# Will this change to a Trainium2 kernel pass its check?

The kernel runs 4 model parts in a row (deberta, fastc, griffin, zamba) on the 8 cores of one Trainium2 chip. It is written with Tile and Bass and kept as a source tree under src/, which a build step joins into one file. The check builds it, runs it in the instruction-level simulator with the race detector on, and compares the outputs with a reference. The source before the change passes.

## The change

~~~diff
--- a/src/common/exchange.py
+++ b/src/common/exchange.py
@@ -1,6 +1,7 @@
 from concourse import mybir
 from concourse.libnrt import PhysicalAddress, get_dma_mask_from_physical, logical_to_physical_core_id
-from src.common.kit import CORES, GROUPS
+CORES = 8
+GROUPS = [list(range(CORES))]
 ROOT_ENGINES = 2
 def route_to_root(arm):
     rank = arm.logical % CORES
@@ -10,27 +11,28 @@
     first = rank * ROOT_ENGINES
     mask = sum(1 << usable[(first + i) % len(usable)] for i in range(ROOT_ENGINES))
     return rank, PhysicalAddress.from_phys(root), mask
-class Exchange:
-    def __init__(self, kit):
-        self.kit = kit
-    def send(self, dst, src, *, root=None, **pattern):
-        reducing = "reduce" in pattern
-        outs = [dst] + ([root.buf] if root else [])
-        with self.kit.tc.collective(replica_groups=GROUPS, shared_outs=outs, shared_ins=[src] if reducing else [], sems=len(outs)) as cc:
-            inc = cc.remote_dma_broadcast_einops(dst, src, remote_sem=cc.sems[0], **pattern)
-            cc.wait_inc(cc.sems[0], inc, acquire=[dst], acquire_for_writing=[src] if reducing else [])
-            if root:
-                self.deliver(cc, cc.sems[1], root)
-    def to_root(self, root):
-        with self.kit.tc.collective(replica_groups=GROUPS, shared_outs=[root.buf], sems=1) as cc:
-            self.deliver(cc, cc.sems[0], root)
-    def deliver(self, cc, sem, root):
+class Part:
+    def __init__(self, buf, place, src=None):
+        self.buf, self.place, self.src = buf, place, src
+class Window:
+    def __init__(self, kit, dsts, root=None):
+        self.kit, self.dsts, self.root = kit, dsts, root
+        outs = dsts + ([root.buf] if root else [])
+        self.block = kit.tc.collective(replica_groups=GROUPS, shared_outs=outs, sems=len(outs))
+        self.cc = self.block.__enter__()
+    def post(self, i, src, **pattern):
+        cc, dst = self.cc, self.dsts[i]
+        inc = cc.remote_dma_broadcast_einops(dst, src, remote_sem=cc.sems[i], **pattern)
+        cc.wait_inc(cc.sems[i], inc, acquire=[dst])
+        return self
+    def deliver(self, src):
+        cc, root, sem = self.cc, self.root, self.cc.sems[len(self.dsts)]
         for arm in self.kit.tc.SwitchCoreId([mybir.EngineType.Pool]):
             rank, pa, mask = route_to_root(arm)
-            cc.remote_dma(root.place(rank), root.src, remote_sem=sem, pid=pa.pnc, routing_id=pa.rid, dma_engine_mask=mask)
+            cc.remote_dma(root.place(rank), src, remote_sem=sem, pid=pa.pnc, routing_id=pa.rid, dma_engine_mask=mask)
             if rank == 0:
                 cc.wait_inc(sem, CORES * ROOT_ENGINES, acquire=[root.buf])
-class Part:
-    def __init__(self, buf, place, src):
-        self.buf, self.place, self.src = buf, place, src
+        return self
+    def close(self):
+        self.block.__exit__(None, None, None)
 
--- a/src/common/export.py
+++ b/src/common/export.py
@@ -1,13 +1,12 @@
-from src.common.exchange import Part
-def rows(k, index, src):
-    n, f = src.shape
-    buf = k.nc.dram_tensor(f"root_out{index}", [8 * n, f], src.dtype)[:, :]
-    return Part(buf, lambda r: buf[r * n : (r + 1) * n, :], src)
-def columns(k, index, src):
-    p, a, f = src.shape
-    buf = k.nc.dram_tensor(f"root_out{index}", [a * p, 8 * f], src.dtype)[:, :]
-    parts = buf.rearrange("(a p) f -> p a f", p=p)
-    return Part(buf, lambda r: parts[:, :, r * f : (r + 1) * f], src)
+from src.common.exchange import CORES, Part
+from src.common.kit import BF
+def rows(k, index, n, f):
+    buf = k.nc.dram_tensor(f"root_out{index}", [CORES * n, f], BF)[:, :]
+    return Part(buf, lambda r: buf[r * n : (r + 1) * n, :])
+def columns(k, index, a, f):
+    buf = k.nc.dram_tensor(f"root_out{index}", [a * 128, CORES * f], BF)[:, :]
+    parts = buf.rearrange("(a p) f -> p a f", p=128)
+    return Part(buf, lambda r: parts[:, :, r * f : (r + 1) * f])
 def store(k, index, part):
     k.nc.sync.dma_start(out=k.outs[index][:, :], in_=part.buf, cond=k.pid < 1)
 
--- a/src/common/fold.py
+++ b/src/common/fold.py
@@ -1,7 +1,7 @@
-from src.common.kit import ALU, F32
+from src.common.kit import AF, ALU, F32
 def fold(k, out, raw, gain, n_k):
     for kt in range(n_k):
         t = k.sb("fold_t", [128, raw.shape[2]], F32)
-        k.nc.gpsimd.tensor_scalar(out=t[:], in0=raw[:, n_k + kt, :], scalar1=gain(n_k + kt), scalar2=1.0, op0=ALU.mult, op1=ALU.mult)
+        k.nc.scalar.activation(out=t[:], in_=raw[:, n_k + kt, :], func=AF.Copy, scale=gain(n_k + kt))
         k.nc.vector.scalar_tensor_tensor(out=out[:, kt, :], in0=raw[:, kt, :], scalar=gain(kt), in1=t[:], op0=ALU.mult, op1=ALU.add)
 
--- a/src/common/kit.py
+++ b/src/common/kit.py
@@ -1,8 +1,7 @@
 from concourse import bass, mybir
+from src.common.exchange import CORES, Window
 BF, F32 = mybir.dt.bfloat16, mybir.dt.float32
 AF, ALU = mybir.ActivationFunctionType, mybir.AluOpType
-CORES = 8
-GROUPS = [list(range(CORES))]
 ds = bass.ds
 class Kit:
     def __init__(self, tc, ins, outs):
@@ -10,13 +9,17 @@
         self.ins = {n: h[tuple(slice(None) for _ in h.shape)] for n, h in ins.items()}
         self.t = {}
         self.pid = self.nc.partition_id()
-        self.arena = self.stream = self.exchange = self.consts = None
+        self.arena = self.stream = self.window = None
     def sb(self, name, shape, dtype=BF):
         tile = self.arena.sb(name, shape, dtype)
         self.t[name] = tile
         return tile
     def ps(self, bank, shape, dtype=F32):
         return self.arena.ps(bank, shape, dtype)
+    def open(self, *dsts, root=None):
+        if self.window:
+            self.window.close()
+        self.window = Window(self, list(dsts), root)
     def __getitem__(self, name):
         return self.t[name]
 
--- /dev/null
+++ b/src/common/reduce.py
@@ -0,0 +1,5 @@
+from src.common.exchange import CORES
+from src.common.matmul import accumulate
+def add_up(k, ps, got):
+    accumulate(k.nc, ps, [(k["ident"][:], got[:, r, :]) for r in range(CORES)])
+
--- a/src/common/rms.py
+++ b/src/common/rms.py
@@ -1,7 +1,7 @@
 from src.common.arena import Span
 from src.common.kit import AF, BF, F32
 def spans(prefix, n, first, last):
-    return [Span(f"{prefix}_sq", 2 * n, first, last, copies=2), Span(f"{prefix}_ss", 4 * n, first, last), Span(f"{prefix}_ss8", 4 * n, first, last),
+    return [Span(f"{prefix}_sq", 2 * n, first, last, copies=2), Span(f"{prefix}_ss", 4 * n, first, last), 
             Span(f"{prefix}_rms", 4 * n, first, last), Span(f"{prefix}_rb", 4 * n, first, last)]
 def own_squares(k, prefix, bank, tiles):
     n = tiles[0].shape[1]
@@ -13,10 +13,6 @@
     row = k.sb(f"{prefix}_ss", [1, n], F32)
     k.nc.vector.tensor_copy(out=row[:], in_=ps[:1])
     return row
-def gather(k, prefix, row, root=None):
-    every = k.sb(f"{prefix}_ss8", [8, row.shape[1]], F32)
-    k.exchange.send(every[:], row[:], repeat="R p t -> S (R p) t", root=root)
-    return every
 def spread(k, prefix, bank, every, count, eps):
     n = every.shape[1]
     ps = k.ps(bank, [128, n], F32)
--- a/src/deberta/attention.py
+++ b/src/deberta/attention.py
@@ -5,7 +5,8 @@
 def run(k):
     sc, tr, mx = Banks(k, [0, 2], 2), Banks(k, [4, 5]), Banks(k, [6, 7])
     ps, out = None, k.sb("d_mix", [128, 2, Q])
-    k.nc.gpsimd.memset(out[64:128, 1, :], 0.0)
+    k.nc.vector.memset(out[64:128, 1, :], 0.0)
+    k.open(k.sb("d_mixr", [128, 2, 8, RUN])[:])
     for h in range(HPC):
         at = 64 * (h % 2)
         q, key = k[f"d_q{h // 2}"][at : at + 64], k[f"d_k{h // 2}"][at : at + 64]
@@ -19,6 +20,5 @@
         if h > 0:
             n = 128 if h == 1 else 64
             k.nc.vector.tensor_copy(out=out[:n, h // 2, ::-1], in_=ps[:n])
-    got = k.sb("d_mixr", [128, 2, 8, RUN])
-    k.exchange.send(got[:], out[:], rearrange="R p h (S t) -> S p h R t")
+    k.window.post(0, out[:], rearrange="R p h (S t) -> S p h R t")
 
--- a/src/fastc/attention.py
+++ b/src/fastc/attention.py
@@ -7,6 +7,7 @@
     nc = k.nc
     sc, tr, mx = Banks(k, [0, 2], 2), Banks(k, [4, 5]), Banks(k, [6, 7])
     out = k.sb("f_mix", [64, 8, WIN])
+    k.open(k.sb("f_mixr", [64, 8, WIN])[:])
     for half in range(2):
         pT = k.sb("sm_pT", [128, softmax.KT, HALF], BF)
         for qt in range(3):
@@ -21,6 +22,5 @@
     for dst, src in (((slice(1, 8), left), (slice(0, 7), slice(OWN - EDGE, OWN))), ((0, left), (7, slice(OWN - EDGE, OWN))),
                      ((slice(0, 7), right), (slice(1, 8), slice(0, EDGE))), ((7, right), (0, slice(0, EDGE)))):
         nc.gpsimd.tensor_copy(out=out[(slice(None), *dst)], in_=out[(slice(None), *src)])
-    got = k.sb("f_mixr", [64, 8, WIN])
-    k.exchange.send(got[:], out[:].rearrange("p s t -> p (s t)"), rearrange="R p (S t) -> S p R t")
+    k.window.post(0, out[:].rearrange("p s t -> p (s t)"), rearrange="R p (S t) -> S p R t")
 
--- a/src/fastc/plan.py
+++ b/src/fastc/plan.py
@@ -10,10 +10,10 @@
         s("f_n", D * 2, "f.ffn1", "f.end", copies=2), s("f_hT", KD * WIN * 2, "f.ffn1", "f.end", copies=2),
         s("f_hid1", KF * OWN * 2, "f.ffn1"), s("f_hid2", KF * OWN * 2, "f.ffn2"),
         s("f_xb1", D * 4, "d.end", "f.ffn1"), s("f_x1", D * 4, "f.ffn1", "f.out"), s("f_x1b", D * 4, "f.qkv", "f.out"),
-        s("f_hall", KD * TOKENS * 2, "f.qkv"), s("f_edge", D * 4, "f.ffn1", "f.out"),
-        s("f_cs", 6 * 128 * 2, "d.in", "d.qkv", copies=2), s("f_C", TOKENS * 2, "d.qkv", "f.qkv"), s("f_S", TOKENS * 2, "d.qkv", "f.qkv"),
-        s("f_sign", 8, "d.in", "d.qkv"), s("f_mask", 40, "d.in", "f.conv"), s("f_side", 8, "d.in", "f.conv"),
-        s("f_perm", WIN * 2, "d.in", "f.conv"), s("f_diag", TAPS * KD * 256, "d.in", "f.conv"),
+        s("f_hall", KD * TOKENS * 2, "f.ffn1", "f.qkv"), s("f_edge", D * 4, "f.ffn1", "f.out"),
+        s("f_cs", 6 * 128 * 2, "d.in", "d.out", copies=2), s("f_C", TOKENS * 2, "d.out", "f.qkv"), s("f_S", TOKENS * 2, "d.out", "f.qkv"),
+        s("f_sign", 8, "d.in", "d.out"), s("f_mask", 40, "d.in", "f.conv"), s("f_side", 8, "d.in", "f.conv"),
+        s("f_perm", WIN * 2, "d.in", "f.conv"), s("f_diag", TAPS * KD * 256, "d.out", "f.conv"),
         s("f_rot", 384 * 4, "f.qkv", copies=4), s("f_qT", TOKENS * 2, "f.qkv", "f.attn"), s("f_kT", TOKENS * 2, "f.qkv", "f.attn"),
         s("f_va", 6 * HD * 2, "f.qkv", "f.attn"), s("f_mix", 8 * WIN * 2, "f.attn", "f.out"), s("f_mixr", 8 * WIN * 2, "f.attn", "f.out"),
         s("f_x2", D * 4, "f.out", "f.ffn2"), s("f_x2b", D * 4, "f.out", "f.ffn2"), s("f_sig", KD * WIN * 4, "f.conv"), s("f_uT", KD * WIN * 2, "f.conv"),
@@ -21,7 +21,7 @@
         s("f_x4", D * 4, "f.end"), s("f_n5", D * 4, "f.end", copies=2), s("y1", D * 2, "f.end", "g.in"), s("f_bv", HD * 2, "d.in", "f.qkv"),
     ]
     out += vectors.spans("f", {n: D for n in ADDS}, "d.in", "f.end")
-    out += Columns.spans("f_cols", 118, "d.in", "d.qkv", "f.end")
+    out += Columns.spans("f_cols", 118, "d.in", "d.out", "f.end")
     return out + softmax.spans("f.attn", "f.attn", 384) + norms.spans("f.ffn1", "f.end")
 def columns(ins):
     def v(name):
--- a/src/fastc/qkv.py
+++ b/src/fastc/qkv.py
@@ -4,22 +4,24 @@
 from src.common.matmul import accumulate
 from src.fastc.config import D, EDGE, EPS, HD, KD, OWN, TOKENS, WIN
 HALF = TOKENS // 2
+def expect(k, root):
+    k.t["f_edges"] = every = k.nc.dram_tensor("f_edges", [64, D], F32)
+    k.open(k.sb("f_hall", [128, KD, TOKENS])[:], every[:, :], root=root)
 def gather(k):
     nc, cols, x1 = k.nc, k["f_cols_"], k["f_x1"]
     n, hT = k.sb("f_n", [OWN, D]), k.sb("f_hT", [128, KD, OWN])
     mean, rstd = norms.layer_stats(k, x1[:OWN], EPS)
     norms.normalize(k, n[:], x1[:OWN], mean, rstd)
     norms.turn(k, Banks(k, [4, 5]), n[:], KD, norms.affine_evac(k, hT, lambda f: cols.at("g_a", f), lambda f: cols.at("b_a", f)))
-    hall = k.sb("f_hall", [128, KD, TOKENS])
-    k.exchange.send(hall[:], hT[:], repeat="R p k t -> S p k (R t)")
-def edges(k, root):
+    k.window.post(0, hT[:], repeat="R p k t -> S p k (R t)").deliver(k["y0"][:])
+def edges(k):
     nc, x1 = k.nc, k["f_x1"]
-    mine, every = k.sb("f_edge", [2 * EDGE, D], F32), nc.dram_tensor("f_edges", [64, D], F32)
-    nc.sync.dma_start(out=mine[:EDGE], in_=x1[:EDGE])
-    nc.sync.dma_start(out=mine[EDGE:], in_=x1[OWN - EDGE : OWN])
-    k.exchange.send(every[:, :], mine[:], repeat="R p f -> S (R p) f", root=root)
-    nc.sync.dma_start(out=x1[OWN : OWN + EDGE], in_=every[ds((k.pid + 7) % 8 * 8 + EDGE, EDGE), :])
-    nc.sync.dma_start(out=x1[OWN + EDGE : WIN], in_=every[ds((k.pid + 1) % 8 * 8, EDGE), :])
+    mine, every = k.sb("f_edge", [2 * EDGE, D], F32), k["f_edges"]
+    nc.gpsimd.dma_start(out=mine[:EDGE], in_=x1[:EDGE])
+    nc.gpsimd.dma_start(out=mine[EDGE:], in_=x1[OWN - EDGE : OWN])
+    k.window.post(1, mine[:], repeat="R p f -> S (R p) f")
+    nc.gpsimd.dma_start(out=x1[OWN : OWN + EDGE], in_=every[ds((k.pid + 7) % 8 * 8 + EDGE, EDGE), :])
+    nc.gpsimd.dma_start(out=x1[OWN + EDGE : WIN], in_=every[ds((k.pid + 1) % 8 * 8, EDGE), :])
     x1b = k.sb("f_x1b", [WIN, D], F32)
     nc.gpsimd.tensor_tensor(out=x1b[:], in0=x1[:WIN], in1=k["f_bo"][:WIN], op=ALU.add)
 def project(k):
@@ -43,8 +45,8 @@
         ps = banks.take([128, HD], F32)
         accumulate(nc, ps[:], [(hall[:, f, t * 128 : (t + 1) * 128], w[:, f, 256:320]) for f in range(KD)])
         nc.vector.tensor_tensor(out=va[:, t, :], in0=ps[:], in1=k["f_bv"][:], op=ALU.add)
-def run(k, root):
+def run(k):
     gather(k)
-    edges(k, root)
+    edges(k)
     project(k)
 
--- a/src/griffin/channels.py
+++ b/src/griffin/channels.py
@@ -1,7 +1,8 @@
 from src.griffin.config import EXT, KR, PART, TOKENS
-def gather(k, name, main, ext):
+def expect(k, name):
     every = k.sb(name, [128, KR, TOKENS])
-    k.exchange.send(every[:, :8, :], main[:], repeat="R p t -> S p R t")
-    k.exchange.send(every[:, 8:, :], ext[:EXT], repeat="R (g p) t -> S (R p) g t", sizes={"p": PART})
-    return every
+    k.open(every[:, :8, :], every[:, 8:, :])
+def post(k, main, ext):
+    k.window.post(0, main[:], repeat="R p t -> S p R t")
+    k.window.post(1, ext[:EXT], repeat="R (g p) t -> S (R p) g t", sizes={"p": PART})
 
--- a/src/griffin/inproj.py
+++ b/src/griffin/inproj.py
@@ -3,20 +3,22 @@
 from src.common.kit import AF, ALU, BF, F32, ds
 from src.common.matmul import accumulate
 from src.common.taps import convolve
+from src.griffin import channels
 from src.griffin.config import BLOCK, EPS, EXT, KB, MAIN, OWN, PAD, TOKENS
-def gather(k, root):
+def expect(k, root):
+    k.open(*(k.sb(name, [128, KB, 768])[:] for name in ("g_h", "g_raw")), root=root)
+def gather(k):
     nc, y1 = k.nc, k["y1"]
     sq, ss = k.sb("f_n5", [OWN, BLOCK], F32), k.sb("ln_mv", [128, 2], F32)
     nc.scalar.activation(out=sq[:], in_=y1[:], func=AF.Square, accum_out=ss[:OWN, 0:1])
     rstd = norms.rstd_of(k, ss[:OWN, 0:1], OWN, EPS, 1.0 / BLOCK)
     yn = k.sb("g_yn", [OWN, BLOCK])
     nc.vector.tensor_scalar(out=yn[:], in0=y1[:], scalar1=rstd, scalar2=None, op0=ALU.mult)
-    for name, src, dst in (("g_ynT", yn, "g_h"), ("g_y1T", y1, "g_raw")):
+    for i, (name, src) in enumerate((("g_ynT", yn), ("g_y1T", y1))):
         t = k.sb(name, [128, KB, OWN])
         norms.turn(k, Banks(k, [4, 5]), src[:], KB, lambda f, ps: nc.vector.tensor_copy(out=t[:, f, :], in_=ps))
-        k.exchange.send(k.sb(dst, [128, KB, 768])[:], t[:], repeat="R p k t -> S p k (R t)", root=root if src is y1 else None)
-    x = k.sb("g_x", [128, TOKENS])
-    nc.gpsimd.tensor_copy(out=x[:], in_=k["g_raw"][:, ds(k.pid % 4, 1), :TOKENS].rearrange("p a t -> p (a t)"))
+        k.window.post(i, t[:], repeat="R p k t -> S p k (R t)")
+    k.window.deliver(y1[:])
 def project(k):
     nc, cols, wf, h = k.nc, k["g_cols_"], k["g_wf"], k["g_h"]
     banks = Banks(k, [0, 1, 2, 3])
@@ -43,7 +45,12 @@
         uc = k.sb("g_uc", [128, TOKENS])
         nc.vector.tensor_copy(out=uc[:n], in_=ps[:n])
         k["g_ucs"].append(uc)
-def run(k, root):
-    gather(k, root)
+def residual(k):
+    k.nc.vector.tensor_copy(out=k.sb("g_x", [128, TOKENS])[:], in_=k["g_raw"][:, ds(k.pid % 4, 1), :TOKENS].rearrange("p a t -> p (a t)"))
+def run(k):
+    gather(k)
+    channels.expect(k, "g_uall")
     project(k)
+    channels.post(k, *k["g_ucs"])
+    residual(k)
 
--- a/src/griffin/mlp.py
+++ b/src/griffin/mlp.py
@@ -2,6 +2,7 @@
 from src.common.arena import Banks
 from src.common.kit import AF, ALU, BF, F32
 from src.common.matmul import accumulate
+from src.common.reduce import add_up
 from src.griffin.config import D, EPS, HID, KD, MH, TOKENS
 def hidden(k):
     nc, w, hall = k.nc, k.stream.get("g_gu"), k["g_hall"]
@@ -14,7 +15,7 @@
     rb = None
     for m in range(MH):
         ps = product(m * 128)
-        rb = rb or rms.spread(k, "g", 5, k["g_every"], D, EPS)
+        rb = rb or rms.spread(k, "g", 5, k["g_ss8"], D, EPS)
         t, gl, glr = k.sb("g_t", [128, TOKENS], F32), k.sb("g_gl", [128, TOKENS], F32), k.sb("g_glr", [128, TOKENS], F32)
         nc.vector.tensor_tensor(out=t[:], in0=ps[:], in1=rb[:], op=ALU.mult)
         nc.scalar.activation(out=gl[:], in_=t[:], func=AF.Gelu_apprx_tanh)
@@ -31,10 +32,11 @@
             nc.scalar.copy(out=part[:, f, :], in_=ps[:])
         else:
             nc.vector.tensor_copy(out=part[:, f, :], in_=ps[:])
-    red = k.sb("g_red", [128, TOKENS])
-    k.exchange.send(red[:], part[:], reduce="R p S t -> S p t", op=ALU.add)
-    y2T = k.sb("y2T", [128, TOKENS])
-    nc.vector.tensor_tensor(out=y2T[:], in0=k["g_x1"][:], in1=red[:], op=ALU.add)
+    k.window.post(0, part[:], rearrange="R p S t -> S p R t")
+def finish(k):
+    ps, y2T = k.ps(0, [128, TOKENS], F32), k.sb("y2T", [128, TOKENS])
+    add_up(k, ps[:], k["g_got"])
+    k.nc.vector.tensor_tensor(out=y2T[:], in0=ps[:], in1=k["g_x1"][:], op=ALU.add)
 def rows(k):
     ps, out = k.ps(6, [128, 4, 128], BF), k.sb("g_rows", [128, 4, 128])
     for a in range(4):
@@ -42,6 +44,7 @@
     k.nc.vector.tensor_copy(out=out[:], in_=ps[:])
     return out
 def run(k):
+    k.open(k.sb("g_got", [128, KD, TOKENS])[:])
     hidden(k)
     down(k)
 
--- a/src/griffin/output.py
+++ b/src/griffin/output.py
@@ -1,17 +1,16 @@
 from src.common import rms
 from src.common.kit import ALU, F32
 from src.common.matmul import accumulate
-from src.griffin.channels import gather
 from src.griffin.config import KD, KR, TOKENS
 def run(k):
     nc, cols, w = k.nc, k["g_cols_"], k.stream.get("g_wo")
-    every = gather(k, "g_tall", *k["g_tss"])
+    every = k["g_tall"]
+    k.open(k.sb("g_hall", [128, KD, TOKENS])[:], k.sb("g_ss8", [8, TOKENS], F32)[:])
     ps = k.ps(3, [128, TOKENS], F32)
     accumulate(nc, ps[:], [(w[:, c, :], every[:, c, :]) for c in range(KR)])
     x1, x1g = k.sb("g_x1", [128, TOKENS], F32), k.sb("g_x1g", [128, TOKENS])
     nc.vector.scalar_tensor_tensor(out=x1[:], in0=ps[:], scalar=cols.at("b_o"), in1=k["g_x"][:], op0=ALU.add, op1=ALU.add)
     nc.vector.tensor_scalar(out=x1g[:], in0=x1[:], scalar1=cols.at("g_m"), scalar2=None, op0=ALU.mult)
-    hall = k.sb("g_hall", [128, KD, TOKENS])
-    k.exchange.send(hall[:], x1g[:], repeat="R p t -> S p R t")
-    k.t["g_every"] = rms.gather(k, "g", rms.own_squares(k, "g", 4, [x1[:]]))
+    k.window.post(0, x1g[:], repeat="R p t -> S p R t")
+    k.window.post(1, rms.own_squares(k, "g", 4, [x1[:]])[:], repeat="R p t -> S (R p) t")
 
--- a/src/griffin/plan.py
+++ b/src/griffin/plan.py
@@ -8,17 +8,17 @@
     s = Span
     out = [
         s("g_yn", BLOCK * 2, "g.in"), s("g_ynT", KB * OWN * 2, "g.in"), s("g_y1T", KB * OWN * 2, "g.in"),
-        s("g_h", KB * 768 * 2, "g.in", "g.proj"), s("g_raw", KB * 768 * 2, "g.in", "g.proj"), s("g_x", ROW, "g.proj", "g.out"),
+        s("g_h", KB * 768 * 2, "f.ffn2", "g.proj"), s("g_raw", KB * 768 * 2, "f.ffn2", "g.proj"), s("g_x", ROW, "g.proj", "g.out"),
         s("g_wf", KB * 2 * CH * 2, "f.ffn2", "g.proj"), s("g_diag", TAPS * 256, "f.ffn2", "g.proj"), s("g_diag_e", TAPS * 64, "f.ffn2", "g.proj"),
         s("g_hc", 8, "f.ffn2", "g.scan"), s("g_hb", 16, "f.ffn2", "g.scan"),
         s("g_side", ROW, "g.proj", "g.scan", copies=2), s("g_u", (TOKENS + PAD) * 2, "g.proj", copies=2), s("g_uc", ROW, "g.proj", "g.scan", copies=2),
-        s("g_uall", KR * ROW, "g.gate"), s("g_ts", ROW, "g.scan", "g.out", copies=2), s("g_tall", KR * ROW, "g.out"),
-        s("g_x1", 2 * ROW, "g.out", "g.end"), s("g_x1g", ROW, "g.out", "g.mlp"), s("g_hall", KD * ROW, "g.mlp"),
+        s("g_uall", KR * ROW, "g.proj", "g.gate"), s("g_ts", ROW, "g.scan", "g.out", copies=2), s("g_tall", KR * ROW, "g.gate", "g.out"),
+        s("g_x1", 2 * ROW, "g.out", "g.end"), s("g_x1g", ROW, "g.out", "g.mlp"), s("g_hall", KD * ROW, "g.out", "g.mlp"), s("g_ss8", 2 * ROW, "g.out", "g.mlp"), s("g_got", KD * ROW, "g.mlp", "g.end"),
         s("g_t", 2 * ROW, "g.mlp", copies=2), s("g_gl", 2 * ROW, "g.mlp", copies=2), s("g_glr", 2 * ROW, "g.mlp", copies=3), s("g_hid", MH * ROW, "g.mlp", "g.down"),
-        s("g_part", KD * ROW, "g.down"), s("g_red", ROW, "g.down", "g.end"), s("y2T", ROW, "g.end", "z.in"), s("g_rows", ROW, "g.end"),
+        s("g_part", KD * ROW, "g.down"), s("y2T", ROW, "g.end", "z.in"), s("g_rows", ROW, "g.end"),
     ]
     out += [s("g_" + n, 2 * ROW, "g.gate", "g.scan", copies=2) for n in ("thr", "thi", "keep", "q", "iu", "trail")]
-    out += Columns.spans("g_cols", 25, "d.in", "d.qkv", "g.end")
+    out += Columns.spans("g_cols", 25, "d.in", "d.out", "g.end")
     return out + rms.spans("g", TOKENS, "g.out", "g.mlp")
 def columns(ins):
     def v(name):
--- a/src/griffin/recurrent.py
+++ b/src/griffin/recurrent.py
@@ -1,12 +1,12 @@
 from src.common.arena import Banks
 from src.common.kit import AF, ALU, F32
 from src.common.matmul import accumulate
-from src.griffin.channels import gather
+from src.griffin import channels
 from src.griffin.config import EXT, KR, MAIN, TOKENS
 TINY = 1e-30
 def gates(k):
     nc, hb, w = k.nc, k["g_hb"], k.stream.get("g_ri")
-    every = gather(k, "g_uall", *k["g_ucs"])
+    every = k["g_uall"]
     banks = Banks(k, [0, 1, 2])
     out = {n: [k.sb("g_" + n, [128, TOKENS], F32) for _ in range(2)] for n in ("thr", "thi")}
     def half_tanh(dst, src, bias):
@@ -37,5 +37,7 @@
         outs.append(ts)
     k.t["g_tss"] = outs
 def run(k):
+    channels.expect(k, "g_tall")
     scan(k, gates(k))
+    channels.post(k, *k["g_tss"])
 
--- a/src/schedule.py
+++ b/src/schedule.py
@@ -1,7 +1,6 @@
 from contextlib import ExitStack
 from src.common import consts, export
 from src.common.arena import Arena
-from src.common.exchange import Exchange
 from src.common.kit import ALU, Kit, ds
 from src.common.stream import RING_BYTES, Stream
 from src.deberta import attention as d_attention
@@ -37,38 +36,48 @@
 def deberta(k):
     d_inputs.turn_x(k)
     d_qkv.run(k)
+    d_attention.run(k)
     f_inputs.build(k)
     k["g_cols_"].build(k, 6)
     k["z_cols_"].build(k, 6)
-    d_attention.run(k)
     d_output.run(k)
     d_mlp.run(k)
 def fastc(k):
+    y0 = export.rows(k, 0, 96, 768)
+    f_qkv.expect(k, y0)
     f_ffn.first(k)
-    y0 = export.rows(k, 0, k["y0"][:])
-    f_qkv.run(k, y0)
+    f_qkv.run(k)
+    f_attention.run(k)
     export.store(k, 0, y0)
-    f_attention.run(k)
     f_output.run(k)
     f_conv.run(k)
     f_ffn.second(k)
     f_tail.run(k)
 def griffin(k):
-    y1 = export.rows(k, 1, k["y1"][:])
-    g_inproj.run(k, y1)
+    y1 = export.rows(k, 1, 96, 512)
+    g_inproj.expect(k, y1)
+    g_inproj.run(k)
+    g_recurrent.run(k)
     export.store(k, 1, y1)
-    g_recurrent.run(k)
     g_output.run(k)
     g_mlp.run(k)
 def zamba(k):
-    y2 = export.columns(k, 2, g_mlp.rows(k)[:])
-    z_inproj.gather(k, y2)
+    y2 = export.columns(k, 2, 4, 128)
+    z_inproj.expect(k, y2)
+    g_mlp.finish(k)
+    z_inproj.gather(k)
+    k.window.deliver(g_mlp.rows(k)[:])
+    z_inproj.project(k)
+    z_inproj.residual(k)
+    z_inproj.convolution(k)
+    z_output.expect(k)
+    z_ssd.run(k)
     export.store(k, 2, y2)
-    z_inproj.project(k)
-    z_inproj.convolution(k)
-    z_ssd.run(k)
-    y3 = export.columns(k, 3, z_output.run(k)[:])
-    k.exchange.to_root(y3)
+    z_output.squares(k)
+    z_output.project(k)
+    y3 = export.columns(k, 3, 2, 256)
+    k.open(root=y3)
+    k.window.deliver(z_output.finish(k)[:]).close()
     export.store(k, 3, y3)
 def run(tc, ins, outs):
     k = Kit(tc, ins, outs)
@@ -76,7 +85,7 @@
     with ExitStack() as stack:
         spans = consts.spans(STAGES[0], STAGES[-1]) + d_plan.spans() + f_plan.spans() + g_plan.spans() + z_plan.spans()
         k.arena = Arena(tc, stack, spans, STAGES, RING_BYTES)
-        k.stream, k.exchange = Stream(k), Exchange(k)
+        k.stream = Stream(k)
         k.stream.add(d_plan.loads(k.ins) + f_plan.loads(k.ins) + g_plan.loads(k.ins) + z_plan.loads(k))
         consts.build(k)
         d_inputs.load(k)
--- a/src/zamba/inproj.py
+++ b/src/zamba/inproj.py
@@ -4,17 +4,18 @@
 from src.common.matmul import accumulate
 from src.common.taps import convolve
 from src.zamba.config import BLOCK, CH, EPS, HEADS, KB, PAD, STATE, TILES, TOKENS
-def gather(k, root):
+def expect(k, root):
+    k.open(k.sb("z_h", [128, KB, TOKENS])[:], k.sb("z_ss8", [8, TOKENS], F32)[:], root=root)
+def gather(k):
     own = k["y2T"][:, :TOKENS]
-    h = k.sb("z_h", [128, KB, TOKENS])
-    k.exchange.send(h[:], own, repeat="R p t -> S p R t")
-    k.t["z_every"] = rms.gather(k, "z", rms.own_squares(k, "z", 7, [own]), root)
-    x = k.sb("z_x", [128, 2, TOKENS])
-    k.nc.gpsimd.tensor_copy(out=x[:], in_=h[:, ds((k.pid % 4) * 2, 2), :])
+    k.window.post(0, own, repeat="R p t -> S p R t")
+    k.window.post(1, rms.own_squares(k, "z", 7, [own])[:], repeat="R p t -> S (R p) t")
+def residual(k):
+    k.nc.vector.tensor_copy(out=k.sb("z_x", [128, 2, TOKENS])[:], in_=k["z_h"][:, ds((k.pid % 4) * 2, 2), :])
 def project(k):
     nc, wf, h = k.nc, k["z_wf"], k["z_h"]
     banks = Banks(k, [0, 1, 2, 3])
-    rb = rms.spread(k, "z", 6, k["z_every"], BLOCK, EPS)
+    rb = rms.spread(k, "z", 6, k["z_ss8"], BLOCK, EPS)
     gz, u = k.sb("z_gz", [128, HEADS, TOKENS]), k.sb("z_u", [128, TILES, TOKENS + PAD + 1])
     nc.gpsimd.memset(u[:, :, :PAD], 0.0)
     def product(at, n):
--- a/src/zamba/output.py
+++ b/src/zamba/output.py
@@ -2,9 +2,10 @@
 from src.common.arena import Banks
 from src.common.kit import ALU, BF, F32
 from src.common.matmul import accumulate
+from src.common.reduce import add_up
 from src.zamba.config import EPS, FT, HEADS, INNER, TOKENS
 def squares(k):
-    k.t["zo_every"] = rms.gather(k, "zo", rms.own_squares(k, "zo", 6, [m[:] for m in k["z_mgs"]]))
+    k.window.post(1, rms.own_squares(k, "zo", 6, [m[:] for m in k["z_mgs"]])[:], repeat="R p t -> S (R p) t")
 def project(k):
     nc, mo = k.nc, k["z_mo"]
     banks, part = Banks(k, [0, 1, 2, 3]), k.sb("z_part", [128, FT, TOKENS])
@@ -16,13 +17,14 @@
             nc.scalar.copy(out=part[:, f, :], in_=ps[:])
         else:
             nc.vector.tensor_copy(out=part[:, f, :], in_=ps[:])
-    red = k.sb("z_red", [128, 2, TOKENS])
-    k.exchange.send(red[:], part[:], reduce="R p (S j) t -> S p j t", op=ALU.add)
+    k.window.post(0, part[:].rearrange("p f t -> p (f t)"), rearrange="R p (S n) -> S p R n")
 def finish(k):
-    nc, rb = k.nc, rms.spread(k, "zo", 7, k["zo_every"], INNER, EPS)
+    nc, rb = k.nc, rms.spread(k, "zo", 7, k["zo_ss8"], INNER, EPS)
+    red = k.ps(0, [128, 2 * TOKENS], F32)
+    add_up(k, red[:], k["z_got"])
     t, y3T = k.sb("z_yt", [128, 2, TOKENS], F32), k.sb("y3T", [128, 2, TOKENS])
     for j in range(2):
-        nc.vector.tensor_tensor(out=t[:, j, :], in0=k["z_red"][:, j, :], in1=rb[:], op=ALU.mult)
+        nc.vector.tensor_tensor(out=t[:, j, :], in0=red[:, j * TOKENS : (j + 1) * TOKENS], in1=rb[:], op=ALU.mult)
         nc.vector.tensor_tensor(out=y3T[:, j, :], in0=t[:, j, :], in1=k["z_x"][:, j, :], op=ALU.add)
     ps, out = k.ps(4, [128, 2, 256], BF), k.sb("z_rows", [128, 2, 256])
     for a in range(2):
@@ -30,8 +32,6 @@
             nc.tensor.transpose(ps[:, a, j * 128 : (j + 1) * 128], y3T[:, j, a * 128 : (a + 1) * 128], k["ident"][:])
     nc.vector.tensor_copy(out=out[:], in_=ps[:])
     return out
-def run(k):
-    squares(k)
-    project(k)
-    return finish(k)
+def expect(k):
+    k.open(k.sb("z_got", [128, 8, 2 * TOKENS])[:], k.sb("zo_ss8", [8, TOKENS], F32)[:])
 
--- a/src/zamba/plan.py
+++ b/src/zamba/plan.py
@@ -9,16 +9,16 @@
 def spans():
     s = Span
     out = [
-        s("z_h", KB * ROW, "z.in", "z.proj"), s("z_x", 2 * ROW, "z.proj", "z.end"), s("z_wf", KB * COLS * 2, "g.gate", "z.proj"), s("fold_t", 2 * 320 * 2, "f.ffn2", "z.proj", copies=2),
+        s("z_h", KB * ROW, "g.end", "z.proj"), s("z_ss8", 2 * ROW, "g.end", "z.proj"), s("z_x", 2 * ROW, "z.proj", "z.end"), s("z_wf", KB * COLS * 2, "g.gate", "z.proj"), s("fold_t", 2 * 320 * 2, "f.ffn2", "z.proj", copies=2),
         s("z_diag", TAPS * TILES * 256, "g.gate", "z.conv"), s("z_mask", 384 * 4, "g.gate", "z.ssd"), s("z_sel", HEADS * 512, "g.gate", "z.ssd"), s("z_one", 4 * TOKENS, "g.gate", "z.ssd"),
         s("z_negA", 4, "g.gate", "z.ssd"), s("z_skip", 4 * HEADS, "d.in", "z.ssd"), s("z_skip16", 2 * HEADS, "d.in", "z.ssd"),
         s("z_gz", HEADS * ROW, "z.proj", "z.ssd"), s("z_t", 2 * ROW, "z.proj", copies=3), s("z_u", TILES * (TOKENS + PAD + 1) * 2, "z.proj", "z.conv"),
         s("z_uc", TILES * ROW, "z.conv", "z.ssd"), s("z_dt", 2 * ROW, "z.proj", "z.ssd", copies=3), s("z_run", 64, "z.ssd"),
         s("z_G", 384 * 4, "z.ssd"), s("z_diff", 384 * 4, "z.ssd", copies=2), s("z_fade", 384 * 4, "z.ssd", copies=2), s("z_link", 384 * 2, "z.ssd", copies=2),
         s("z_vd", 2 * HEADS * 256, "z.ssd"), s("z_mg", 2 * ROW, "z.ssd", copies=5), s("z_mo", HEADS * ROW, "z.ssd", "z.out"),
-        s("z_part", FT * ROW, "z.out"), s("z_red", 2 * ROW, "z.out", "z.end"), s("z_yt", 4 * ROW, "z.end"), s("y3T", 2 * ROW, "z.end"), s("z_rows", 2 * ROW, "z.end"),
+        s("z_part", FT * ROW, "z.out"), s("z_got", 16 * ROW, "z.ssd", "z.end"), s("zo_ss8", 2 * ROW, "z.ssd", "z.end"), s("z_yt", 4 * ROW, "z.end"), s("y3T", 2 * ROW, "z.end"), s("z_rows", 2 * ROW, "z.end"),
     ]
-    out += Columns.spans("z_cols", 16 + TAPS * TILES + HEADS + 2, "d.in", "d.qkv", "z.end")
+    out += Columns.spans("z_cols", 16 + TAPS * TILES + HEADS + 2, "d.in", "d.out", "z.end")
     return out + rms.spans("z", TOKENS, "z.in", "z.conv") + rms.spans("zo", TOKENS, "z.ssd", "z.end")
 def columns(k):
     def v(name):
~~~

## Review

The diff moves f_inputs.build and the two cols builds behind d_attention.run in src/schedule.py and moves stages of their spans to d.out. This look asks what STAGES lists, and where the build calls stand.

~~~text
$ cat -n src/schedule.py | sed -n '1,80p'
1	from contextlib import ExitStack
2	from src.common import consts, export
3	from src.common.arena import Arena
4	from src.common.exchange import Exchange
5	from src.common.kit import ALU, Kit, ds
6	from src.common.stream import RING_BYTES, Stream
7	from src.deberta import attention as d_attention
8	from src.deberta import inputs as d_inputs
9	from src.deberta import mlp as d_mlp
10	from src.deberta import output as d_output
11	from src.deberta import plan as d_plan
12	from src.deberta import qkv as d_qkv
13	from src.deberta.config import STAGES as D_STAGES
14	from src.fastc import attention as f_attention
15	from src.fastc import conv as f_conv
16	from src.fastc import ffn as f_ffn
17	from src.fastc import inputs as f_inputs
18	from src.fastc import output as f_output
19	from src.fastc import plan as f_plan
20	from src.fastc import qkv as f_qkv
21	from src.fastc import tail as f_tail
22	from src.fastc.config import STAGES as F_STAGES
23	from src.griffin import inproj as g_inproj
24	from src.griffin import inputs as g_inputs
25	from src.griffin import mlp as g_mlp
26	from src.griffin import output as g_output
27	from src.griffin import plan as g_plan
28	from src.griffin import recurrent as g_recurrent
29	from src.griffin.config import STAGES as G_STAGES
30	from src.zamba import inproj as z_inproj
31	from src.zamba import inputs as z_inputs
32	from src.zamba import output as z_output
33	from src.zamba import plan as z_plan
34	from src.zamba import ssd as z_ssd
35	from src.zamba.config import STAGES as Z_STAGES
36	STAGES = D_STAGES + F_STAGES + G_STAGES + Z_STAGES
37	def deberta(k):
38	    d_inputs.turn_x(k)
39	    d_qkv.run(k)
40	    f_inputs.build(k)
41	    k["g_cols_"].build(k, 6)
42	    k["z_cols_"].build(k, 6)
43	    d_attention.run(k)
44	    d_output.run(k)
45	    d_mlp.run(k)
46	def fastc(k):
47	    f_ffn.first(k)
48	    y0 = export.rows(k, 0, k["y0"][:])
49	    f_qkv.run(k, y0)
50	    export.store(k, 0, y0)
51	    f_attention.run(k)
52	    f_output.run(k)
53	    f_conv.run(k)
54	    f_ffn.second(k)
55	    f_tail.run(k)
56	def griffin(k):
57	    y1 = export.rows(k, 1, k["y1"][:])
58	    g_inproj.run(k, y1)
59	    export.store(k, 1, y1)
60	    g_recurrent.run(k)
61	    g_output.run(k)
62	    g_mlp.run(k)
63	def zamba(k):
64	    y2 = export.columns(k, 2, g_mlp.rows(k)[:])
65	    z_inproj.gather(k, y2)
66	    export.store(k, 2, y2)
67	    z_inproj.project(k)
68	    z_inproj.convolution(k)
69	    z_ssd.run(k)
70	    y3 = export.columns(k, 3, z_output.run(k)[:])
71	    k.exchange.to_root(y3)
72	    export.store(k, 3, y3)
73	def run(tc, ins, outs):
74	    k = Kit(tc, ins, outs)
75	    k.add, k.ds = ALU.add, ds
76	    with ExitStack() as stack:
77	        spans = consts.spans(STAGES[0], STAGES[-1]) + d_plan.spans() + f_plan.spans() + g_plan.spans() + z_plan.spans()
78	        k.arena = Arena(tc, stack, spans, STAGES, RING_BYTES)
79	        k.stream, k.exchange = Stream(k), Exchange(k)
80	        k.stream.add(d_plan.loads(k.ins) + f_plan.loads(k.ins) + g_plan.loads(k.ins) + z_plan.loads(k))
~~~

The first lines printed show the build calls at lines 40-42 and the arena made from STAGES and the spans at line 78, which Kit.sb calls into; the stage names and the end of run() were not shown. This look asks how Arena places a Span in bytes and whether one tile can share memory with another.

~~~text
$ cat -n src/common/arena.py | sed -n '1,80p'
1	from concourse import bass
2	SBUF_BYTES = 190 * 1024
3	BANK_BYTES = 2048
4	BANKS = 8
5	ALIGN = 32
6	class Span:
7	    def __init__(self, name, nbytes, first, last=None, copies=1):
8	        self.name, self.first, self.last, self.copies = name, first, last or first, copies
9	        self.nbytes = -(-nbytes // ALIGN) * ALIGN
10	def lay_out(spans, stages, base):
11	    at = {s: i for i, s in enumerate(stages)}
12	    named = {}
13	    for s in spans:
14	        one = named.setdefault(s.name, (s.nbytes, s.copies, []))
15	        assert one[:2] == (s.nbytes, s.copies) and at[s.first] <= at[s.last], s.name
16	        one[2].append((at[s.first], at[s.last]))
17	    placed, plan = [], {}
18	    def weight(item):
19	        _, (nbytes, copies, lives) = item
20	        return -sum(b - a for a, b in lives), -nbytes * copies
21	    for name, (nbytes, copies, lives) in sorted(named.items(), key=weight):
22	        size = nbytes * copies
23	        busy = sorted((o, o + n) for o, n, other in placed if any(x <= b and a <= y for a, b in lives for x, y in other))
24	        off = base
25	        for lo, hi in busy:
26	            if off + size <= lo:
27	                break
28	            off = max(off, hi)
29	        assert off + size <= SBUF_BYTES, f"{name}: {off + size} bytes of {SBUF_BYTES}"
30	        placed.append((off, size, lives))
31	        plan[name] = (off, nbytes, copies)
32	    return plan
33	class Arena:
34	    def __init__(self, tc, stack, spans, stages, base):
35	        self.plan = lay_out(spans, stages, base)
36	        self.turn = {}
37	        self.sbuf = stack.enter_context(tc.tile_pool(name="arena", bufs=1))
38	        self.psum = stack.enter_context(tc.tile_pool(name="banks", bufs=1, space=bass.MemoryType.PSUM))
39	    def sb(self, name, shape, dtype):
40	        off, nbytes, copies = self.plan[name]
41	        i = self.turn.get(name, 0)
42	        self.turn[name] = i + 1
43	        return self.sbuf.tile(shape, dtype, name=f"{name}_{i}", tag=f"{name}_{i}", offset=off + nbytes * (i % copies))
44	    def at(self, name, off, shape, dtype):
45	        return self.sbuf.tile(shape, dtype, name=name, tag=name, offset=off)
46	    def ps(self, bank, shape, dtype):
47	        i = self.turn["bank"] = self.turn.get("bank", 0) + 1
48	        return self.psum.tile(shape, dtype, name=f"ps{i}", tag=f"ps{i}", offset=bank * BANK_BYTES)
49	class Banks:
50	    def __init__(self, kit, banks, width=1):
51	        self.kit, self.banks, self.width, self.i = kit, banks, width, 0
52	    def take(self, shape, dtype):
53	        bank = self.banks[self.i % len(self.banks)]
54	        self.i += 1
55	        return self.kit.ps(bank, shape, dtype)
~~~

lay_out keeps a Span apart from those whose stages overlap its own and may let others share its bytes (src/common/arena.py:23-31), so a tile used outside its span may lie on another live tile. The diff starts f_diag, f_C and f_S at d.out. This look asks where src/fastc/inputs.py, named in src/schedule.py:17, first takes those tiles and which engines write them.

~~~text
$ cat -n src/fastc/inputs.py | sed -n '1,70p'
1	from src.common import vectors
2	from src.common.kit import ALU, BF, F32, ds
3	from src.fastc.config import EDGE, KD, OWN, TAPS, WIN
4	from src.fastc.plan import ADDS, columns
5	def load(k):
6	    nc, ins = k.nc, k.ins
7	    k.t["f_cols_"] = cols = columns(ins)
8	    cols.load(k, nc.sync)
9	    vectors.load(k, "f", {n: ins["fastc_" + v] for n, v in ADDS.items()} | {"bv": ins["fastc_b_v"]}, nc.sync)
10	    for name in ("cos", "sin"):
11	        raw = k.sb("f_cs", [128, 6, 128])
12	        k.t["f_" + name] = raw
13	        for b in range(4):
14	            nc.sync.dma_start(out=raw[:, :, 32 * b : 32 * b + 32], in_=ins["fastc_" + name].rearrange("(a p) e -> p a e", p=128))
15	    sign = k.sb("f_sign", [128, 2], F32)
16	    for q, (c, s) in enumerate(((0.125, -0.125), (0.125, 0.125), (1.0, -1.0), (1.0, 1.0))):
17	        nc.gpsimd.memset(sign[32 * q : 32 * q + 32, 0:1], c)
18	        nc.gpsimd.memset(sign[32 * q : 32 * q + 32, 1:2], s)
19	    mask, side = k.sb("f_mask", [128, 10], F32), k.sb("f_side", [128, 2], F32)
20	    nc.gpsimd.memset(mask[:], 1.0)
21	    nc.gpsimd.memset(mask[:, 0:1], 0.0)
22	    nc.gpsimd.memset(mask[:, 9:10], 0.0)
23	    nc.gpsimd.tensor_copy(out=side[:, 0:1], in_=mask[:, ds(k.pid, 1)])
24	    nc.gpsimd.tensor_copy(out=side[:, 1:2], in_=mask[:, ds(k.pid + 2, 1)])
25	    window_order(k)
26	def window_order(k):
27	    nc, perm = k.nc, k.sb("f_perm", [WIN, WIN])
28	    nc.gpsimd.memset(perm[:], 0.0)
29	    for rows, first in ((OWN, EDGE), (EDGE, 0), (EDGE, OWN + EDGE)):
30	        row0 = 0 if rows == OWN else (OWN if first == 0 else OWN + EDGE)
31	        cols = perm[:, first : first + rows]
32	        nc.gpsimd.affine_select(out=cols, in_=cols, pattern=[[1, rows]], compare_op=ALU.not_equal, fill=1.0, base=row0, channel_multiplier=-1)
33	def build(k):
34	    nc, cols = k.nc, k["f_cols_"]
35	    cols.build(k, 1)
36	    for i, name in enumerate(("cos", "sin")):
37	        ps = k.ps(2 + i, [128, 768], BF)
38	        for a in range(6):
39	            nc.tensor.transpose(ps[:, a * 128 : (a + 1) * 128], k["f_" + name][:, a, :], k["ident"][:])
40	        out = k.sb("f_C" if i == 0 else "f_S", [128, 768])
41	        nc.vector.tensor_scalar(out=out[:], in0=ps[:], scalar1=k["f_sign"][:, i : i + 1], scalar2=None, op0=ALU.mult)
42	    diag = k.sb("f_diag", [128, TAPS, KD, 128])
43	    for j in range(TAPS):
44	        for f in range(KD):
45	            nc.gpsimd.tensor_scalar(out=diag[:, j, f, :], in0=k["ident"][:], scalar1=cols.at("taps", j * KD + f), scalar2=1.0, op0=ALU.mult, op1=ALU.mult)
~~~

f_inputs.build takes f_C, f_S and f_diag itself (src/fastc/inputs.py:33-45), after d_attention.run in the diff, so the later first stage fits if that stage is d.out. It also calls cols.build. This look asks, in src/common/columns.py, which Span stages the three arguments give to the staging tile and to the built tile.

~~~text
$ cat -n src/common/columns.py | sed -n '1,45p'
1	from src.common.arena import Span
2	from src.common.kit import BF, F32
3	class Columns:
4	    def __init__(self, name, entries):
5	        self.name, self.entries, self.where, n = name, entries, {}, 0
6	        for key, pieces in entries:
7	            rows = pieces[0][1].shape[0]
8	            self.where[key] = (n, rows, max(c + ap.shape[1] for c, ap in pieces))
9	            n += rows
10	        assert n <= 128, (name, n)
11	        self.n = n
12	    @staticmethod
13	    def spans(name, n, build_first, build_last, last):
14	        return [Span(name + "_rows", 256, build_first, build_last), Span(name, 4 * n, build_first, last)]
15	    def load(self, k, queue):
16	        rows = k.sb(self.name + "_rows", [self.n, 128], BF)
17	        if any(w < 128 for _, _, w in self.where.values()):
18	            k.nc.gpsimd.memset(rows[:], 0.0)
19	        for key, pieces in self.entries:
20	            r, n, _ = self.where[key]
21	            for c, ap in pieces:
22	                queue.dma_start(out=rows[r : r + n, c : c + ap.shape[1]], in_=ap)
23	        self.rows = rows
24	    def build(self, k, bank):
25	        turned = k.ps(bank, [128, self.n], BF)
26	        k.nc.tensor.transpose(turned[:], self.rows[:], k["ident"][: self.n, : self.n])
27	        self.cols = k.sb(self.name, [128, self.n], F32)
28	        k.nc.vector.tensor_copy(out=self.cols[:], in_=turned[:])
29	    def at(self, key, i=0, part=slice(None)):
30	        r, n, w = self.where[key]
31	        assert i < n
32	        c = self.cols[:w, r + i : r + i + 1]
33	        return c if part == slice(None) else self.cols[part, r + i : r + i + 1]
34	    def all(self, key):
35	        r, n, w = self.where[key]
36	        return self.cols[:w, r : r + n]
37	def rows_of(ap, width=128):
38	    return [(0, ap.rearrange("(r w) -> r w", w=width))]
39	def row(*parts):
40	    out, c = [], 0
41	    for v in parts:
42	        out.append((c, v.unsqueeze(0)))
43	        c += v.shape[0]
44	    return out
~~~

Columns.spans keeps the rows from build_first to build_last and the columns from build_first on (src/common/columns.py:13-14), which closes use of the columns before their stage. Open: the windows the diff holds open across stages, whose tiles can be replaced before close. This look asks where collective, its wait_inc and acquire are defined.

~~~text
$ grep -rnE 'def (collective|wait_inc|remote_dma|remote_dma_broadcast_einops|_?acquire\w*|_?release\w*)\b|class \w*Collective|shared_outs|acquire_for_writing' lib/concourse
(library or docs, not printed)
~~~

The grep pointed to lib/concourse/tile.py:603 for TileCollectiveContext, with lines of its docstring from 629 on and its field shared_outs at line 692. This look asks what entry and exit synchronize, and whether a buffer may be replaced before exit.

~~~text
$ cat -n lib/concourse/tile.py | sed -n '603,682p'
(library or docs, not printed)
~~~

Lines 603-682 of lib/concourse/tile.py showed that the ready signals and transfers of collectives on the same barrier semaphores keep their program order on Pool, that a ready signal waits until the arrivals already announced have come in on its own slots, on the slots of the collective before it under the same token and, on trn2, on certain older slots that a wait_inc has named in the meantime, except for those which that preceding collective settled, and that acquire or acquire_for_writing declares when data is ready; they did not show entry, exit or tile replacement. This look asks where that file handles shared outputs, ready signals, ring slots and exit.

~~~text
$ grep -rnE 'shared_outs|shared_ins|def __exit__|def __enter__|def collective|_ready|ring of|COLLECTIVE_SEM|alloc_collective|end_collective|collective_end|nested' lib/concourse/tile.py
(library or docs, not printed)
~~~

That list named no place that decides what entry and exit do with replaced tiles; that stays open. The diff moves the dynamic slices of g_x and z_x to nc.vector, edge copies to nc.gpsimd, and fold to AF.Copy. This look asks where src/ already uses such forms, and what STAGES and deberta spans say.

~~~text
$ grep -rnE 'k\.pid|gpsimd\.dma_start|AF\.Copy|STAGES = |RING_BYTES =|"y0"|d_mix|fold\(|collective|OWN, |f_diag|\[k\.nc\.|g_rows|_cs"' src
src/griffin/config.py:9:STAGES = ["g.in", "g.proj", "g.gate", "g.scan", "g.out", "g.mlp", "g.down", "g.end"]
src/griffin/inproj.py:6:from src.griffin.config import BLOCK, EPS, EXT, KB, MAIN, OWN, PAD, TOKENS
src/griffin/inproj.py:9:    sq, ss = k.sb("f_n5", [OWN, BLOCK], F32), k.sb("ln_mv", [128, 2], F32)
src/griffin/inproj.py:10:    nc.scalar.activation(out=sq[:], in_=y1[:], func=AF.Square, accum_out=ss[:OWN, 0:1])
src/griffin/inproj.py:11:    rstd = norms.rstd_of(k, ss[:OWN, 0:1], OWN, EPS, 1.0 / BLOCK)
src/griffin/inproj.py:12:    yn = k.sb("g_yn", [OWN, BLOCK])
src/griffin/inproj.py:19:    nc.gpsimd.tensor_copy(out=x[:], in_=k["g_raw"][:, ds(k.pid % 4, 1), :TOKENS].rearrange("p a t -> p (a t)"))
src/griffin/inputs.py:20:    fold(k, wf, k.stream.get("g_yu"), lambda i: cols.at("g_a", i), KB)
src/griffin/mlp.py:39:    ps, out = k.ps(6, [128, 4, 128], BF), k.sb("g_rows", [128, 4, 128])
src/griffin/plan.py:5:from src.griffin.config import BLOCK, CH, D, HID, KB, KD, KR, MAIN, MH, OWN, PAD, PART, TAPS, TOKENS
src/griffin/plan.py:18:        s("g_part", KD * ROW, "g.down"), s("g_red", ROW, "g.down", "g.end"), s("y2T", ROW, "g.end", "z.in"), s("g_rows", ROW, "g.end"),
src/deberta/config.py:10:STAGES = ["d.in", "d.qkv", "d.attn", "d.out", "d.mlp", "d.end"]
src/deberta/output.py:4:from src.deberta.config import D, EPS, KD, OWN, RUN
src/deberta/output.py:6:    nc, w, got = k.nc, k.stream.get("d_wo"), k["d_mixr"]
src/deberta/output.py:14:            nc.tensor.matmul(ps[:OWN, lo:hi], lhsT=stay, rhs=row[:, lo:hi], start=i == 0, stop=i == len(steps) - 1)
src/deberta/output.py:15:    y = k.sb("d_y", [OWN, D], F32)
src/deberta/output.py:16:    nc.vector.tensor_tensor(out=y[:], in0=ps[:OWN, :D], in1=k["d_xb"][:], op=ALU.add)
src/deberta/output.py:17:    n = k.sb("d_n", [OWN, D])
src/deberta/output.py:23:    t, x1 = k.sb("d_x1", [OWN, D], F32), k.sb("d_x1", [OWN, D], F32)
src/deberta/inputs.py:5:from src.deberta.config import D, HPC, KD, OWN, POS, Q, RUN, TOKENS
src/deberta/inputs.py:9:    half = k.pid % 2
src/deberta/inputs.py:32:    own = k.sb("d_xown", [OWN, D])
src/deberta/inputs.py:33:    nc.sync.dma_start(out=own[:], in_=x[ds(k.pid * OWN, OWN), :])
src/deberta/inputs.py:48:        mine = xT[:, f, :].rearrange("p (s i) -> p s i", s=8)[:, :, ds(k.pid % 2 * RUN, RUN)]
src/deberta/inputs.py:51:    xb = k.sb("d_xb", [OWN, D], F32)
src/deberta/mlp.py:14:    y = k.sb("d_y2", [OWN, D], F32)
src/deberta/mlp.py:15:    nc.vector.tensor_tensor(out=y[:], in0=ps[:OWN, :D], in1=k["d_res"][:], op=ALU.add)
src/deberta/mlp.py:17:    n, g = k.sb("d_n2", [OWN, D], F32), k.sb("d_n2", [OWN, D], F32)
src/deberta/mlp.py:20:    y0 = k.sb("y0", [OWN, D])
src/deberta/plan.py:13:        Span("d_mix", 2 * Q * 2, "d.attn", "d.out"), Span("d_mixr", 8 * 2 * RUN * 2, "d.attn", "d.out"),
src/deberta/plan.py:16:        Span("d_y2", D * 4, "d.end", "d.end"), Span("d_n2", D * 4, "d.end", "d.end", copies=2), Span("y0", D * 2, "d.end", "f.ffn1"),
src/deberta/attention.py:7:    ps, out = None, k.sb("d_mix", [128, 2, Q])
src/deberta/attention.py:22:    got = k.sb("d_mixr", [128, 2, 8, RUN])
src/schedule.py:36:STAGES = D_STAGES + F_STAGES + G_STAGES + Z_STAGES
src/schedule.py:48:    y0 = export.rows(k, 0, k["y0"][:])
src/common/export.py:12:    k.nc.sync.dma_start(out=k.outs[index][:, :], in_=part.buf, cond=k.pid < 1)
src/common/stream.py:4:RING_BYTES = SLOT_BYTES * SLOTS
src/common/fold.py:2:def fold(k, out, raw, gain, n_k):
src/common/exchange.py:19:        with self.kit.tc.collective(replica_groups=GROUPS, shared_outs=outs, shared_ins=[src] if reducing else [], sems=len(outs)) as cc:
src/common/exchange.py:25:        with self.kit.tc.collective(replica_groups=GROUPS, shared_outs=[root.buf], sems=1) as cc:
(75 lines in all)
~~~

The printed list of lib/concourse/tile.py stopped before the definition of collective itself, so what entry and exit do stays open. This look asks where in that file the collective is constructed, where its ready signal is built, and where it yields to the body.

~~~text
$ grep -rnE 'TileCollectiveContext\(|    def collective\(|^        yield|contextmanager|_collective_ready_signals\.add|was released|still open|open collective' lib/concourse/tile.py
(library or docs, not printed)
~~~

The last two greps placed STAGES d.attn directly before d.out, y0 in d.end to f.ffn1, and found the collective at lib/concourse/tile.py:2266 with its context at line 2520. Open: z_got may lie on z_h while z_h's window is open. This look asks what precedes and follows that construction at entry and exit.

~~~text
$ cat -n lib/concourse/tile.py | sed -n '2478,2557p'
(library or docs, not printed)
~~~

Lines 2478-2552 showed that the first entry signal, issued by Pool at high priority, releases the shared buffers unless siblings is set; exit was not shown and stays open. From the diff's edges and residual hunks, this look asks whether src/ already uses Pool DMA, AF.Copy, dynamic slices off Pool, and who reads the moved f_ tiles.

~~~text
$ grep -rnE 'gpsimd\.dma_start|queue|nc\.vector.*(ds\(|mine)|mine|AF\.Copy|f_cols_|g_cols_|z_cols_|\["f_(diag|C|S|sign|cos|sin)"\]' src
src/griffin/output.py:7:    nc, cols, w = k.nc, k["g_cols_"], k.stream.get("g_wo")
src/griffin/inproj.py:21:    nc, cols, wf, h = k.nc, k["g_cols_"], k["g_wf"], k["g_h"]
src/griffin/inputs.py:7:    k.t["g_cols_"] = cols = columns(k.ins)
src/griffin/inputs.py:10:    nc, cols = k.nc, k["g_cols_"]
src/deberta/inputs.py:48:        mine = xT[:, f, :].rearrange("p (s i) -> p s i", s=8)[:, :, ds(k.pid % 2 * RUN, RUN)]
src/deberta/inputs.py:49:        nc.gpsimd.tensor_copy(out=xq[:, f, ::-1].rearrange("p (s i) -> p s i", s=8), in_=mine)
src/schedule.py:41:    k["g_cols_"].build(k, 6)
src/schedule.py:42:    k["z_cols_"].build(k, 6)
src/common/vectors.py:4:def load(k, prefix, names, queue):
src/common/vectors.py:6:        queue.dma_start(out=k.sb(f"{prefix}_{name}", [128, v.shape[0]])[:], in_=v.partition_broadcast(128))
src/common/columns.py:15:    def load(self, k, queue):
src/common/columns.py:22:                queue.dma_start(out=rows[r : r + n, c : c + ap.shape[1]], in_=ap)
src/build.py:121:            mine = bound(body) | {x.arg for x in args}
src/build.py:122:            mine -= {g for x in ast.walk(n) if isinstance(x, ast.Global) for g in x.names}
src/build.py:123:            inner = [s for s in scopes if not isinstance(s, frozenset)] + [mine]
src/build.py:133:            mine = {x.id for g in n.generators for x in ast.walk(g.target) if isinstance(x, ast.Name)}
src/build.py:134:            inner = [s for s in scopes if not isinstance(s, frozenset)] + [mine]
src/fastc/inputs.py:7:    k.t["f_cols_"] = cols = columns(ins)
src/fastc/inputs.py:34:    nc, cols = k.nc, k["f_cols_"]
src/fastc/inputs.py:41:        nc.vector.tensor_scalar(out=out[:], in0=ps[:], scalar1=k["f_sign"][:, i : i + 1], scalar2=None, op0=ALU.mult)
src/fastc/conv.py:7:    nc, cols, w = k.nc, k["f_cols_"], k.stream.get("f_pw1")
src/fastc/conv.py:27:    nc, cols = k.nc, k["f_cols_"]
src/fastc/conv.py:31:        accumulate(nc, ps[:OWN, f * 128 : (f + 1) * 128], [(uT[:, f, j : j + OWN], k["f_diag"][:, j, f, :]) for j in range(TAPS)])
src/fastc/ffn.py:7:    nc, cols = k.nc, k["f_cols_"]
src/fastc/qkv.py:8:    nc, cols, x1 = k.nc, k["f_cols_"], k["f_x1"]
src/fastc/qkv.py:17:    mine, every = k.sb("f_edge", [2 * EDGE, D], F32), nc.dram_tensor("f_edges", [64, D], F32)
src/fastc/qkv.py:18:    nc.sync.dma_start(out=mine[:EDGE], in_=x1[:EDGE])
src/fastc/qkv.py:19:    nc.sync.dma_start(out=mine[EDGE:], in_=x1[OWN - EDGE : OWN])
src/fastc/qkv.py:20:    k.exchange.send(every[:, :], mine[:], repeat="R p f -> S (R p) f", root=root)
src/fastc/qkv.py:26:    nc, w, cols, hall = k.nc, k.stream.get("f_qkv"), k["f_cols_"], k["f_hall"]
src/zamba/inproj.py:34:    nc, cols = k.nc, k["z_cols_"]
src/zamba/inputs.py:8:    k.t["z_cols_"] = cols = columns(k)
src/zamba/inputs.py:14:    nc, cols = k.nc, k["z_cols_"]
src/zamba/inputs.py:33:        fold(k, wf[:, :, i * CHUNK : i * CHUNK + n], k.stream.get(name), lambda f: k["z_cols_"].at("g_a", f), KB)
src/zamba/ssd.py:48:        nc.vector.tensor_scalar(out=mo[:, h, :], in0=mg[:], scalar1=k["z_cols_"].at("g_o", h), scalar2=None, op0=ALU.mult)
~~~

That list showed f_ tile readers in fastc, one dynamic-slice read on Pool, and no Pool DMA, AF.Copy or vector slice precedent; the list was complete. This look asks which code runs around the collective's yield and whether partition_id and Copy have engine or scale restrictions.

~~~text
$ grep -rnE 'def partition_id|FunctionType\.Copy\b|yield (opened|c|cc|tcc|ctx|coll\w*)$|_open_collective|def open_collective|self\._collective_(entry|open|close|end)\w*\(|opened\._?(close|exit|finish|end|check)\w*' lib/concourse
(library or docs, not printed)
~~~

The last grep showed stubs of partition_id in bass_primitives_rust.pyi:388 and bass_core_rust.pyi:1545; it showed neither exit code nor a Copy restriction, so both remain open.

## Verdict

1. The change opens each collective before its producer, posts later, replaces reduce broadcasts by matmul sums, and builds the fastc, griffin and zamba columns after attention. 2. Late build: d.out directly follows d.attn (src/deberta/config.py:10). The diff extends f_cs, f_sign and the column rows to d.out and starts f_C, f_S and f_diag there; the columns still start at d.in. src/fastc/inputs.py:33-45 and src/common/columns.py:24-28 take them in build, and the printed readers of f_diag and f_cols_ stand in fastc. d_mix and d_mixr live d.attn to d.out (src/deberta/plan.py:13), so src/common/arena.py:23 separates them from the new tiles. 3. Early receipt: the signal at lib/concourse/tile.py:2482-2487 releases the shared buffers unless siblings is set, and the diff starts f_hall, g_h and z_h no later than the opening. 4. g_rows ends at g.end but is now written in z.in. The tiles in the diff whose spans start at z.in are z_sq and z_ss, used before it, and z_rms and z_rb, taken later by spread; z_h and z_ss8 also live in g.end, so they are apart. 5. Pool order: sends precede the next opening, and for collectives that share barrier semaphores and token lib/concourse/tile.py:612-624 keeps the ready signal and transfers of the next one behind the core's own receives of the one before, as far as these are announced and not settled, so a cycle is unlikely. 6. Open: close after z_got may have replaced z_h, the total layout size, the vector slices, Pool DMA and Copy's scale. The replaced tile weighs most; its readers are issued before z_got is taken, so it likely comes out harmless.

Forecast: passes.

## The check

~~~text
tile_stack_deberta_fastc_griffin_zamba.py: 48 modules, 1487 lines
Relative error of output 0 in the simulator: 3.487e-03
Relative error of output 1 in the simulator: 4.725e-03
Relative error of output 2 in the simulator: 7.269e-03
Relative error of output 3 in the simulator: 8.352e-03
1 passed
~~~

## What the pass rests on

The changed kernel passed, with output errors up to 8.352e-03. The diff gives each buffer in dsts its wait in Window.post, and root.buf its own in deliver. This look asks how those lines stand in the changed src/common/exchange.py, since the wait's acquire is the candidate for removal.

~~~text
$ cat -n src/common/exchange.py | sed -n '1,40p'
1	from concourse import mybir
2	from concourse.libnrt import PhysicalAddress, get_dma_mask_from_physical, logical_to_physical_core_id
3	CORES = 8
4	GROUPS = [list(range(CORES))]
5	ROOT_ENGINES = 2
6	def route_to_root(arm):
7	    rank = arm.logical % CORES
8	    root = logical_to_physical_core_id(arm.logical - rank, arm.node_id_4, trn_type="TRN2")
9	    free = get_dma_mask_from_physical(arm.pa.phys, root)
10	    usable = [e for e in range(16) if free >> e & 1]
11	    first = rank * ROOT_ENGINES
12	    mask = sum(1 << usable[(first + i) % len(usable)] for i in range(ROOT_ENGINES))
13	    return rank, PhysicalAddress.from_phys(root), mask
14	class Part:
15	    def __init__(self, buf, place, src=None):
16	        self.buf, self.place, self.src = buf, place, src
17	class Window:
18	    def __init__(self, kit, dsts, root=None):
19	        self.kit, self.dsts, self.root = kit, dsts, root
20	        outs = dsts + ([root.buf] if root else [])
21	        self.block = kit.tc.collective(replica_groups=GROUPS, shared_outs=outs, sems=len(outs))
22	        self.cc = self.block.__enter__()
23	    def post(self, i, src, **pattern):
24	        cc, dst = self.cc, self.dsts[i]
25	        inc = cc.remote_dma_broadcast_einops(dst, src, remote_sem=cc.sems[i], **pattern)
26	        cc.wait_inc(cc.sems[i], inc, acquire=[dst])
27	        return self
28	    def deliver(self, src):
29	        cc, root, sem = self.cc, self.root, self.cc.sems[len(self.dsts)]
30	        for arm in self.kit.tc.SwitchCoreId([mybir.EngineType.Pool]):
31	            rank, pa, mask = route_to_root(arm)
32	            cc.remote_dma(root.place(rank), src, remote_sem=sem, pid=pa.pnc, routing_id=pa.rid, dma_engine_mask=mask)
33	            if rank == 0:
34	                cc.wait_inc(sem, CORES * ROOT_ENGINES, acquire=[root.buf])
35	        return self
36	    def close(self):
37	        self.block.__exit__(None, None, None)
~~~

The previous lines of lib/concourse/tile.py at 627-630 said that data readiness is declared through acquire or acquire_for_writing, yet not what an empty list does. This look asks where wait_inc of the context is defined in that file and which of its lines handle acquire.

~~~text
$ grep -rnE 'wait_inc\(|acquire:|acquire_for_writing:|not acquire|\*acquire|block_collective: ' lib/concourse/tile.py
(library or docs, not printed)
~~~

The grep pointed to lib/concourse/tile.py:727-797, where acquire defaults to an empty tuple; line 26 of src/common/exchange.py acquires the posted dsts[i], and line 34 root.buf. This look asks whether an empty acquire is accepted and which instructions then still wait for arrivals.

~~~text
$ cat -n lib/concourse/tile.py | sed -n '727,806p'
(library or docs, not printed)
~~~

Lines 737-756 of lib/concourse/tile.py showed that, for a buffer named in acquire, the accesses this core makes to it afterwards wait for the arrivals, and that other instructions can wait too; whether a wait that executes nothing may name no buffer was not shown. This look asks which instructions in src/fastc/qkv.py first read f_hall, the first buffer of a two-buffer window.

~~~text
$ cat -n src/fastc/qkv.py | sed -n '7,52p'
7	def expect(k, root):
8	    k.t["f_edges"] = every = k.nc.dram_tensor("f_edges", [64, D], F32)
9	    k.open(k.sb("f_hall", [128, KD, TOKENS])[:], every[:, :], root=root)
10	def gather(k):
11	    nc, cols, x1 = k.nc, k["f_cols_"], k["f_x1"]
12	    n, hT = k.sb("f_n", [OWN, D]), k.sb("f_hT", [128, KD, OWN])
13	    mean, rstd = norms.layer_stats(k, x1[:OWN], EPS)
14	    norms.normalize(k, n[:], x1[:OWN], mean, rstd)
15	    norms.turn(k, Banks(k, [4, 5]), n[:], KD, norms.affine_evac(k, hT, lambda f: cols.at("g_a", f), lambda f: cols.at("b_a", f)))
16	    k.window.post(0, hT[:], repeat="R p k t -> S p k (R t)").deliver(k["y0"][:])
17	def edges(k):
18	    nc, x1 = k.nc, k["f_x1"]
19	    mine, every = k.sb("f_edge", [2 * EDGE, D], F32), k["f_edges"]
20	    nc.gpsimd.dma_start(out=mine[:EDGE], in_=x1[:EDGE])
21	    nc.gpsimd.dma_start(out=mine[EDGE:], in_=x1[OWN - EDGE : OWN])
22	    k.window.post(1, mine[:], repeat="R p f -> S (R p) f")
23	    nc.gpsimd.dma_start(out=x1[OWN : OWN + EDGE], in_=every[ds((k.pid + 7) % 8 * 8 + EDGE, EDGE), :])
24	    nc.gpsimd.dma_start(out=x1[OWN + EDGE : WIN], in_=every[ds((k.pid + 1) % 8 * 8, EDGE), :])
25	    x1b = k.sb("f_x1b", [WIN, D], F32)
26	    nc.gpsimd.tensor_tensor(out=x1b[:], in0=x1[:WIN], in1=k["f_bo"][:WIN], op=ALU.add)
27	def project(k):
28	    nc, w, cols, hall = k.nc, k.stream.get("f_qkv"), k["f_cols_"], k["f_hall"]
29	    qT, kT = k.sb("f_qT", [64, TOKENS]), k.sb("f_kT", [64, TOKENS])
30	    banks = Banks(k, [0, 1, 2, 3])
31	    for lo in (0, HALF):
32	        turned = []
33	        for at, bias, table in ((0, "bqk", "f_C"), (128, "bsw", "f_S")):
34	            ps = banks.take([128, HALF], F32)
35	            accumulate(nc, ps[:], [(w[:, f, at : at + 128], hall[:, f, lo : lo + HALF]) for f in range(KD)])
36	            t = k.sb("f_rot", [128, HALF], F32)
37	            nc.vector.scalar_tensor_tensor(out=t[:], in0=ps[:], scalar=cols.at(bias), in1=k[table][:, lo : lo + HALF], op0=ALU.add, op1=ALU.mult)
38	            turned.append(t)
39	        for i, out in enumerate((qT, kT)):
40	            part = slice(64 * i, 64 * i + 64)
41	            nc.vector.tensor_tensor(out=out[:, lo : lo + HALF], in0=turned[0][part], in1=turned[1][part], op=ALU.add)
42	    va = k.sb("f_va", [128, 6, HD])
43	    banks = Banks(k, [6, 7])
44	    for t in range(6):
45	        ps = banks.take([128, HD], F32)
46	        accumulate(nc, ps[:], [(hall[:, f, t * 128 : (t + 1) * 128], w[:, f, 256:320]) for f in range(KD)])
47	        nc.vector.tensor_tensor(out=va[:, t, :], in0=ps[:], in1=k["f_bv"][:], op=ALU.add)
48	def run(k):
49	    gather(k)
50	    edges(k)
51	    project(k)
~~~

src/fastc/qkv.py:35 first reads f_hall in accumulate, and lines 23-24 read f_edges. The open question is whether the acquire in src/common/exchange.py:26 protects these reads, or whether the order of posts and later openings does so without it.

Line 26 of src/common/exchange.py ties the arrivals on cc.sems[i] to dsts[i]. The patch makes each wait in post acquire dsts[-1], so one-buffer windows such as d_mixr stay as they are and f_hall, the first buffer of its window, is left out of its wait's acquire. Nothing printed but that acquire puts the reads in src/fastc/qkv.py:35 behind the peers' writes. Those reads should then start before the arrivals, on unwritten or older bytes, or unordered with the writes.

~~~diff
--- a/src/common/exchange.py
+++ b/src/common/exchange.py
@@ -23,7 +23,7 @@
     def post(self, i, src, **pattern):
         cc, dst = self.cc, self.dsts[i]
         inc = cc.remote_dma_broadcast_einops(dst, src, remote_sem=cc.sems[i], **pattern)
-        cc.wait_inc(cc.sems[i], inc, acquire=[dst])
+        cc.wait_inc(cc.sems[i], inc, acquire=[self.dsts[-1]])
         return self
     def deliver(self, src):
         cc, root, sem = self.cc, self.root, self.cc.sems[len(self.dsts)]
~~~

The build should succeed and the run likely fails at the reads of f_hall in project: a read of uninitialized or conflicting bytes, or else a RaceCondition between a peer's write and that read.

~~~text
tile_stack_deberta_fastc_griffin_zamba.py: 48 modules, 1487 lines
E   concourse.bass_interp.WorkerRaceCondition: Worker process crashed during simulation: 1 (exit code 1), 3 (exit code 1), 4 (exit code 1), 7 (exit code 1)
E   Worker 1 raised bass_rust.RaceCondition: Multi-core race on f_hall_0_1018: prior op issued by core 0, current op issued by core 0 (detected on core 0)
E   READ(f_hall_0_1018) without proper synchronization with prior op WRITE(f_hall_0_1018) that updates collective_1_88 to 2, but this READ only waited on collective_1_88 >= 0.
E   Prior Instruction I-1173 :  PL RemoteDMABroadcastHostgenTriggerAnt wait:S[monotonic_255]>=R[Pool_monotonic_255_cnt] out=[dt.bfloat16@f_hall_0_1018_set:[[3072, 128], [1, 3072]]] in=[dt.bfloat16@f_hT_1_1155_set:[[384, 128], [1, 384]]] contiguous_bytes=192 remote_sem=102 remote_sem_name=collective_1_88 local_sem_update=SyncUpdate(sync_type='semaphore', id=132, ant_name='DMAHOSTGEN3_88', update_mode='sem-add-imm', update_value=16, update_reg=None) src_stride_d=0 src_stride_i=262144 src_stride_j=192 dst_stride_s=192 dst_stride_i=262144 dst_stride_j=1536 dim_i=128 dim_j=4 dst_shared=False cce=0 cce_dtype=0 replica_group_size=8 port_peer_only=False  layer=timed_kernel
E   Current Instruction I-1772 :  PE Matmult wait:S[DMAHOSTGEN3_88]>=16 out=[dt.float32@ps61_1771_set:[[384, 128], [1, 384]]] in=[dt.bfloat16@f_hall_0_1018_set:[[3072, 128], [1, 384]], dt.bfloat16@w_f_qkv_1761_set:[[1280, 128], [1, 128]]] start_tensor_calc=True stop_tensor_calc=False tile_size=(128, 128) tile_position=(0, 0) ldweights=False  layer=timed_kernel
E   Prior WRITE AP: PhysicalAccessPattern(ap=[[3072, 128], [768, 4], [1, 96]], offset=0, dtype=dt.bfloat16, dynamic_ap_info=None, memref='f_hall_0_1018', memsetref='f_hall_0_1018_set', shape_register=None, bass_ap=None)
E   Current READ AP: PhysicalAccessPattern(ap=[[3072, 128], [1, 384]], offset=0, dtype=dt.bfloat16, dynamic_ap_info=None, memref='f_hall_0_1018', memsetref='f_hall_0_1018_set', shape_register=None, bass_ap=None)
E   Shadow view of prior WRITE:1011
E   Shadow view of current READ:1013
E   Prior Instruction Traceback:
E     File "test_sim_stack_deberta_fastc_griffin_zamba.py", line 1161, in test_tile_stack_deberta_fastc_griffin_zamba
E       _rtest()
E     File "test_sim_stack_deberta_fastc_griffin_zamba.py", line 867, in test_tile_stack_deberta_fastc_griffin_zamba
E       _ret = tile_stack_deberta_fastc_griffin_zamba_kernel(tc, ins, outs)
E     File "src/main.py:9, in tile_stack_deberta_fastc_griffin_zamba_kernel
E       schedule__run(tc, ins, outs)
E     File "src/schedule.py:96, in schedule__run
E       schedule__fastc(k)
E     File "src/schedule.py:49, in schedule__fastc
E       fastc_qkv__run(k)
E     File "src/fastc/qkv.py:49, in fastc_qkv__run
E       fastc_qkv__gather(k)
E     File "src/fastc/qkv.py:16, in fastc_qkv__gather
E       k.window.post(0, hT[:], repeat="R p k t -> S p k (R t)").deliver(k["y0"][:])
E     File "src/common/exchange.py:25, in post
E       inc = cc.remote_dma_broadcast_einops(dst, src, remote_sem=cc.sems[i], **pattern)
E     File "concourse/tile.py", line 989, in remote_dma_broadcast_einops
E     File "concourse/bass.py", line 830, in remote_dma_broadcast_einops
E   Current Instruction Traceback:
E     File "test_sim_stack_deberta_fastc_griffin_zamba.py", line 1161, in test_tile_stack_deberta_fastc_griffin_zamba
E       _rtest()
E     File "test_sim_stack_deberta_fastc_griffin_zamba.py", line 867, in test_tile_stack_deberta_fastc_griffin_zamba
E       _ret = tile_stack_deberta_fastc_griffin_zamba_kernel(tc, ins, outs)
E     File "src/main.py:9, in tile_stack_deberta_fastc_griffin_zamba_kernel
E       schedule__run(tc, ins, outs)
E     File "src/schedule.py:96, in schedule__run
E       schedule__fastc(k)
E     File "src/schedule.py:49, in schedule__fastc
...
E     File "src/common/matmul.py:6, in common_matmul__accumulate
E       nc.tensor.matmul(out, lhsT=lhsT, rhs=rhs, start=i == 0, stop=i == last)
E   caused by RuntimeError: in instruction I-1772: OpDebugInfo(OpDebugInfoData { op_name: None, tensorizer_id: None, filename: Some("tile_stack_deberta_fastc_griffin_zamba.py"), lineno: Some(489), bass_funcname: Some("common_matmul__accumulate"), kernel_name: Some("test_tile_stack_deberta_fastc_griffin_zamba:timed_kernel"), 
E   (The other workers' errors are in this exception's `raised`, and on stderr.)
1 failed
~~~

## Why

In src/common/exchange.py, Window.post sends a broadcast into dsts[i] and follows it with wait_inc on cc.sems[i], naming that same buffer in acquire. The changed kernel passed with this line. With acquire pointed at dsts[-1] instead, worker 1 raised RaceCondition: a PE Matmult read f_hall, the first buffer of its window, having waited on collective_1_88 only for >= 0, while core 0's own broadcast write raised that semaphore to 2. The runs do not isolate the earlier openings, the later column builds, the moved g_rows, or the closing of a window after one of its tiles may have been replaced.

In these runs the kernel passed where the wait after each broadcast acquired the buffer which that broadcast filled, and raced where f_hall was left out of its wait's acquire.

Read before the verdict: src/schedule.py:1-80, src/common/arena.py:1-80, src/fastc/inputs.py:1-70, src/common/columns.py:1-45, lib/concourse/tile.py:603-682, lib/concourse/tile.py:2478-2557.
